# Will this change to a Trainium2 kernel pass its check?

The kernel runs 3 model parts in a row (unet, rnnt, qwen05) on the 8 cores of one Trainium2 chip. It is written with Tile and Bass and kept as a source tree under src/, which a build step joins into one file. The check builds it, runs it in the instruction-level simulator with the race detector on, and compares the outputs with a reference. The source before the change passes.

## The change

~~~diff
--- a/src/common/attend.py
+++ b/src/common/attend.py
@@ -11,7 +11,7 @@
     values: list
     bias: object
     out: object
-def run(k, s, items, p, pt, soft, mask, scores, turns, outs, at, lag, by_act=lambda n: n % 3 != 1, beside=lambda s, step, late: None):
+def run(k, s, items, p, pt, soft, mask, scores, turns, outs, at, lag, by_act=lambda n: n % 3 != 1, fill=None, beside=lambda s, step, late: None):
     nc, banks = k.nc, k.arena.banks
     total = len(items)
     scored, peaks, exps, turned, copied, inverse, mixed, done = ([None] * total for _ in range(8))
@@ -42,6 +42,8 @@
             tiles, w = len(it.values), soft[0:rows, n, :]
             if n >= 2 and turns == outs:
                 s.pe.wait(s.dve, done[n - 2])
+            for _ in range(fill[1] if fill and n == 0 else 0):
+                nc.tensor.matmul(banks(turns[1]), lhsT=k.c.ident[:], rhs=fill[0][:, 0:512], start=True, stop=True)
             s.pe.wait(s.act, exps[n])
             turned[n] = s.pe.up(turn.blocks(k, bank, [p[n % len(p)][0:rows, r * 128 : r * 128 + 128] for r in range(tiles)], rows))
             s.dve.wait(s.act, exps[n])
@@ -55,6 +57,8 @@
             ps, w = banks(outs[n % 2])[0:rows, at : at + 64], soft[0:rows, n, :]
             if n >= 2 and turns != outs:
                 s.pe.wait(s.dve, done[n - 2])
+            for _ in range(fill[2] if fill else 0):
+                nc.tensor.matmul(banks(outs[n % 2])[:, 64:512], lhsT=k.c.ident[:], rhs=fill[0][:, 0:448], start=True, stop=True)
             s.pe.wait(*copied[n])
             mixed[n] = s.pe.up(matmul.accumulate(k, ps, ((pt[n % 2][:, r * rows : r * rows + rows], v) for r, v in enumerate(it.values))))
             s.dve.wait(s.pe, mixed[n])
--- a/src/common/stream.py
+++ b/src/common/stream.py
@@ -48,6 +48,9 @@
                     self.queue.dma_start(out=load.out, in_=load.source).then_inc(sem, 16)
                 counts[sem] = counts.get(sem, 0) + 16 * len(group)
                 done[(sem, counts[sem])] = [t[:] for t in {load.tensor.name: load.tensor for load in group}.values()]
+    def pause(self):
+        with self.tc.tile_critical(done={}):
+            self.queue.wait_ge(self.gate, self.opened)
     def beside(self, loads):
         tensors = {load.tensor.name: load.tensor for load in loads}.values()
         with self.tc.tile_critical(done={(self.landed, 16 * len(loads)): [t[:] for t in tensors]}):
--- a/src/qwen05/config.py
+++ b/src/qwen05/config.py
@@ -9,7 +9,8 @@
 HID = 608
 HT = ((0, 128), (128, 128), (256, 128), (384, 128), (512, 96))
 EPS = 1e-6
-FILL = 8
+FILL = 14
+STEP_FILL = (2, 1)
 ROW, MIX, PART, LANES = 0, 1, 2, 4
 OUT = 8
 FIRST = 640
--- a/src/qwen05/fold.py
+++ b/src/qwen05/fold.py
@@ -12,6 +12,8 @@
         for i in range(2):
             for b in range(2):
                 mm = k.nc.tensor.matmul(h.x[b], lhsT=self.p.fold[:, i, :], rhs=h.parts[i][:, cols[b]], start=False, stop=True, skip_group_check=True)
+                if self.last and i == b == 0:
+                    k.stream.open(mm)
         s.pe.up(mm)
         if self.last:
             for b, (line, copy) in enumerate(((s.dve, k.nc.vector.tensor_copy), (s.act, k.nc.scalar.copy))):
--- a/src/qwen05/heads.py
+++ b/src/qwen05/heads.py
@@ -3,7 +3,7 @@
 from src.qwen05 import config as cf
 class Heads(order.Stage):
     def __init__(self, k, p, h, w, norm=None, behind=False):
-        self.k, self.p, self.h, self.layer, self.norm, self.behind = k, p, h, w.layer, norm, behind
+        self.k, self.p, self.h, self.w, self.norm, self.behind = k, p, h, w, norm, behind
     def items(self):
         p, h, out = self.p, self.h, []
         for n in range(4):
@@ -12,12 +12,12 @@
             keys = [(0, cf.HALF * f.g, f.k[rows, :]) for f in p.halves[: h.g]] + [(0, cf.HALF * h.g, h.k[rows, 0:own])]
             values = [p.halves[r // 2].v[:, r % 2, rows] for r in range(t + 1)]
             q = h.q[rows, t % 2 * 128 : t % 2 * 128 + 128]
-            out.append(attend.Item(q=q, keys=keys, shape=(1, 128 * (t + 1)), masked=True, values=values, bias=p.bv[:, self.layer, rows], out=h.mix[t % 2][:, rows]))
+            out.append(attend.Item(q=q, keys=keys, shape=(1, 128 * (t + 1)), masked=True, values=values, bias=p.bv[:, self.w.layer, rows], out=h.mix[t % 2][:, rows]))
         return out
     def uses(self):
         k, p, h = self.k, self.p, self.h
         psum, known = k.arena.over(0, 2, 4, 6), [x for f in p.halves[: h.g + 1] for x in (f.k, f.v)]
-        parts = dict(pe=[h.q, *known, p.mask, k.c.ident, *p.p, *p.pt, *psum], act=[*psum, h.soft, *p.p, *p.pt], dve=[*psum, h.soft, *p.pt, p.bv])
+        parts = dict(pe=[h.q, self.w.v, *known, p.mask, k.c.ident, *p.p, *p.pt, *psum], act=[*psum, h.soft, *p.p, *p.pt], dve=[*psum, h.soft, *p.pt, p.bv])
         for line, tensors in (self.norm.uses() if self.norm else {}).items():
             parts[line] = parts.get(line, []) + tensors
         return parts
@@ -32,8 +32,9 @@
             if (step, late) in steps:
                 norm.step(s, steps[step, late])
         scores = [k.arena.pairs[x][:, b : b + 1, :] for x in (0, 3) for b in range(2)]
+        fill = (self.w.v[:].rearrange("p t c -> p (t c)"), *cf.STEP_FILL)
         by_act = (lambda n: n % 2 == 1) if norm else (lambda n: n > 1)
-        done = attend.run(k, s, self.items(), p.p, p.pt, h.soft, p.mask[:], scores, (4, 5), (2, 0), 0, 3, by_act, beside)
+        done = attend.run(k, s, self.items(), p.p, p.pt, h.soft, p.mask[:], scores, (4, 5), (2, 0), 0, 3, by_act, fill, beside)
         for t in range(2):
             s.finished(s.dve, done[3 - 2 * t], h.mix[t])
     def send(self):
--- a/src/schedule.py
+++ b/src/schedule.py
@@ -60,6 +60,7 @@
         k.store(0, u.slots, range(6))
         qwen_norm.first(k, q, r.yrows, r)
         qwen_layer.run(k, q, w, in_qwen)
+        k.stream.pause()
         for h in q.halves:
             k.store(2, h.slots, h.tiles)
 
~~~

## Review

The change adds filler matmuls in attend.run, a gate opening in fold.py, and a pause on the stream queue in schedule.py. This look is to find out how the stream counts its gate, which queue it uses, and what the gate wait guards.

~~~text
$ cat -n src/common/stream.py | sed -n '1,75p'
1	from typing import NamedTuple
2	from src.common.arena import BYTES
3	RING = 3
4	PIECE = 340_000
5	class Load(NamedTuple):
6	    tensor: object
7	    out: object
8	    source: object
9	def whole(tensor, source):
10	    return Load(tensor, tensor[:], source)
11	def size(load):
12	    n = BYTES[load.tensor.dtype]
13	    for x in load.out.shape:
14	        n *= x
15	    return n
16	def pieces(load):
17	    n, count = load.out.shape[1], -(-size(load) // PIECE)
18	    step = -(-n // count)
19	    return [Load(load.tensor, load.out[:, x : min(x + step, n)], load.source[:, x : min(x + step, n)]) for x in range(0, n, step)]
20	class Stream:
21	    def __init__(self, k):
22	        self.tc, self.queue = k.tc, k.nc.sync
23	        self.ring = [k.tc.alloc_semaphore(f"load{i}") for i in range(RING)]
24	        self.gate, self.opened, self.turn = k.tc.alloc_semaphore("gate"), 0, 0
25	        self.other, self.landed = k.nc.scalar, k.tc.alloc_semaphore("load_act")
26	    def open(self, inst):
27	        inst.then_inc(self.gate, 1)
28	        self.opened += 1
29	        return self.opened
30	    def send(self, groups, gates=()):
31	        gates, parts = [*gates] + [self.opened] * (len(groups) - len(gates)), []
32	        for gate, group in zip(gates, groups):
33	            if sum(size(load) for load in group) <= PIECE:
34	                parts.append((gate, group))
35	            else:
36	                parts += [(gate, [piece]) for load in group for piece in pieces(load)]
37	        done, counts, passed = {}, {}, 0
38	        with self.tc.tile_critical(done=done):
39	            for gate, group in parts:
40	                if gate > passed:
41	                    self.queue.wait_ge(self.gate, gate)
42	                    passed = gate
43	                sem = self.ring[self.turn % RING]
44	                self.turn += 1
45	                if counts.get(sem):
46	                    self.queue.wait_ge(sem, counts[sem])
47	                for load in group:
48	                    self.queue.dma_start(out=load.out, in_=load.source).then_inc(sem, 16)
49	                counts[sem] = counts.get(sem, 0) + 16 * len(group)
50	                done[(sem, counts[sem])] = [t[:] for t in {load.tensor.name: load.tensor for load in group}.values()]
51	    def beside(self, loads):
52	        tensors = {load.tensor.name: load.tensor for load in loads}.values()
53	        with self.tc.tile_critical(done={(self.landed, 16 * len(loads)): [t[:] for t in tensors]}):
54	            for load in loads:
55	                self.other.dma_start(out=load.out, in_=load.source).then_inc(self.landed, 16)
~~~

The stream queue is nc.sync, and a gate wait is for the cumulative number of opens at build time (lines 26 to 43). This look is to find the order of all stages and sends, and what comes before and after the new pause.

~~~text
$ cat -n src/schedule.py | sed -n '1,80p'
1	from src.common import fill
2	from src.common.kernel import Kernel
3	from src.qwen05 import config as qwen_config
4	from src.qwen05 import layer as qwen_layer
5	from src.qwen05 import load as qwen_load
6	from src.qwen05 import norm as qwen_norm
7	from src.qwen05 import plan as qwen_plan
8	from src.qwen05 import tables as qwen_tables
9	from src.rnnt import layer as rnnt_layer
10	from src.rnnt import load as rnnt_load
11	from src.rnnt import plan as rnnt_plan
12	from src.unet import layer as unet_layer
13	from src.unet import load as unet_load
14	from src.unet import plan as unet_plan
15	def run(tc, ins, outs):
16	    k = Kernel(tc, ins, outs)
17	    u, r, q = unet_plan.Plan(k), rnnt_plan.Plan(k), qwen_plan.Plan(k)
18	    w = [qwen_plan.Weights(k, i) for i in range(2)]
19	    send = k.stream.send
20	    def in_unet(stage):
21	        if stage == "conv1":
22	            send(unet_load.second(k, u) + rnnt_load.w_in(k, r, 0, 3) + qwen_load.mixed(k, w[0], 0, 0))
23	            qwen_tables.fixed(k, q)
24	        elif stage == "norm2":
25	            qwen_tables.vectors(k, q)
26	            qwen_tables.angles(k, q)
27	            rnnt_layer.prepare(k, r)
28	        elif stage == "conv2":
29	            send(rnnt_load.w_in(k, r, 3, 5) + qwen_load.mixed(k, w[0], 0, 1))
30	        elif stage == "heads":
31	            send(unet_load.fourth(k, u) + rnnt_load.second(k, r) + rnnt_load.third(k, r))
32	    def in_qwen(i, stage):
33	        if stage == "start":
34	            fill.run(k, k.arena.pairs[2], r.w_in, qwen_config.FILL)
35	        elif i == 0 and stage == "project a":
36	            send(qwen_load.up(k, w[0], 0)[:1])
37	        elif i == 0 and stage == "project b":
38	            send(qwen_load.up(k, w[0], 0)[1:] + qwen_load.down(k, w[0], 0))
39	        elif i == 0 and stage == "up a":
40	            k.rows(1, q.out1)
41	            send(qwen_load.projections(k, w[1], 1) + qwen_load.mixed(k, w[1], 1, 0) + qwen_load.mixed(k, w[1], 1, 1))
42	        elif i == 0 and stage == "up b":
43	            send(qwen_load.up(k, w[1], 1)[:1])
44	        elif i == 1 and stage == "project a":
45	            send(qwen_load.up(k, w[1], 1)[1:])
46	        elif i == 1 and stage == "project b":
47	            send(qwen_load.down(k, w[1], 1))
48	    with tc.manual_schedule(), k.x.open(u.shared + q.shared):
49	        send(unet_load.first(k, u) + qwen_load.vectors(k, q) + rnnt_load.first(k, r))
50	        k.stream.beside(unet_load.third(k, u))
51	        k.table("Silu")
52	        unet_layer.run(k, u, in_unet, lambda: (rnnt_layer.ahead(k, r), [r.w_back, r.state0, *k.arena.over(4)]))
53	        k.table("Sigmoid")
54	        gates = rnnt_layer.steps(k, r, u.y, u.yrows, u.yout)
55	        unet_layer.send(k, u)
56	        send(rnnt_load.fourth(k, r) + qwen_load.projections(k, w[0], 0), [*gates, gates[-1]])
57	        k.table("Exp")
58	        rnnt_layer.mlp(k, r)
59	        k.x.arrive(hold=True)
60	        k.store(0, u.slots, range(6))
61	        qwen_norm.first(k, q, r.yrows, r)
62	        qwen_layer.run(k, q, w, in_qwen)
63	        for h in q.halves:
64	            k.store(2, h.slots, h.tiles)
~~~

Separately from the schedule, the new fold.py line opens the gate on the first matmul of a Fold that has last set. This look is to find what stands around it: the loop, the up call after it, and the reader of the result.

~~~text
$ cat -n src/qwen05/fold.py | sed -n '1,50p'
1	from src.common import order
2	from src.qwen05 import config as cf
3	class Fold(order.Stage):
4	    def __init__(self, k, p, h, last=False):
5	        self.k, self.p, self.h, self.last = k, p, h, last
6	    def uses(self):
7	        h = self.h
8	        return dict(pe=[self.p.fold, *h.parts, h.bank]) | (dict(dve=[h.bank], act=[h.bank]) if self.last else {})
9	    def emit(self, s):
10	        k, h = self.k, self.h
11	        cols = [slice(b * cf.WIDE, (b + 1) * cf.WIDE) for b in range(2)]
12	        for i in range(2):
13	            for b in range(2):
14	                mm = k.nc.tensor.matmul(h.x[b], lhsT=self.p.fold[:, i, :], rhs=h.parts[i][:, cols[b]], start=False, stop=True, skip_group_check=True)
15	        s.pe.up(mm)
16	        if self.last:
17	            for b, (line, copy) in enumerate(((s.dve, k.nc.vector.tensor_copy), (s.act, k.nc.scalar.copy))):
18	                line.wait(s.pe, s.pe.n)
19	                s.finished(line, line.up(copy(h.h[:, cols[b]], h.x[b])), h.h)
20	    def send(self):
21	        if self.last:
22	            self.k.x.gather([(self.h.lane + cf.ROW, self.h.slots[:], self.h.h[:])], "R t c -> S t R c")
~~~

The change also adds filler matmuls to banks turns[1] and outs[n % 2] in attend.run. This look is to find which waits stand before and after those writes in the unchanged function.

~~~text
$ cat -n src/common/attend.py | sed -n '1,75p'
1	from typing import NamedTuple
2	from concourse import mybir
3	from src.common import matmul
4	from src.common import turn
5	ALU, ACTF, AX = mybir.AluOpType, mybir.ActivationFunctionType, mybir.AxisListType
6	class Item(NamedTuple):
7	    q: object
8	    keys: list
9	    shape: tuple
10	    masked: bool
11	    values: list
12	    bias: object
13	    out: object
14	def run(k, s, items, p, pt, soft, mask, scores, turns, outs, at, lag, by_act=lambda n: n % 3 != 1, beside=lambda s, step, late: None):
15	    nc, banks = k.nc, k.arena.banks
16	    total = len(items)
17	    scored, peaks, exps, turned, copied, inverse, mixed, done = ([None] * total for _ in range(8))
18	    for step in range(total + lag + 1):
19	        n = step
20	        if n < total:
21	            it, ps, rows = items[n], scores[n % len(scores)], items[n].q.shape[1]
22	            (count, width), w = it.shape, soft[0:rows, n, :]
23	            view = ps[0:rows, 0:count, 0:width]
24	            for x, (b, first, keys) in enumerate(it.keys):
25	                more = it.masked and x == len(it.keys) - 1
26	                mm = nc.tensor.matmul(ps[0:rows, b, first : first + keys.shape[1]], lhsT=it.q, rhs=keys, start=True, stop=not more)
27	            if it.masked:
28	                mm = nc.tensor.matmul(ps[:, 0, width - 128 : width], lhsT=k.c.ident[:], rhs=mask, start=False, stop=True)
29	            scored[n] = s.pe.up(mm)
30	            s.dve.wait(s.pe, scored[n])
31	            peaks[n] = s.dve.up(nc.vector.tensor_reduce(out=w[:, 0:1], in_=view, axis=AX.XY, op=ALU.max, negate=True))
32	            beside(s, step, False)
33	            s.act.wait(s.dve, peaks[n])
34	            if n >= len(p):
35	                s.act.wait(s.pe, turned[n - len(p)])
36	            out = p[n % len(p)][0:rows, 0 : width * count].rearrange("p (b c) -> p b c", c=width)
37	            exps[n] = s.act.up(nc.scalar.activation(out=out, in_=view, func=ACTF.Exp, bias=w[:, 0:1], scale=1.0, accum_out=w[:, 1:2]))
38	        beside(s, step, True)
39	        n = step - lag
40	        if 0 <= n < total:
41	            it, bank, rows = items[n], banks(turns[n % 2]), items[n].q.shape[1]
42	            tiles, w = len(it.values), soft[0:rows, n, :]
43	            if n >= 2 and turns == outs:
44	                s.pe.wait(s.dve, done[n - 2])
45	            s.pe.wait(s.act, exps[n])
46	            turned[n] = s.pe.up(turn.blocks(k, bank, [p[n % len(p)][0:rows, r * 128 : r * 128 + 128] for r in range(tiles)], rows))
47	            s.dve.wait(s.act, exps[n])
48	            inverse[n] = s.dve.up(nc.vector.reciprocal(w[:, 2:3], w[:, 1:2]))
49	            line, copy = (s.act, nc.scalar.copy) if by_act(n) else (s.dve, nc.vector.tensor_copy)
50	            line.wait(s.pe, turned[n])
51	            copied[n] = line, line.up(copy(pt[n % 2][:, 0 : tiles * rows], turn.view(bank, 128, tiles * rows)))
52	        n = step - lag - 1
53	        if n >= 0:
54	            it, rows = items[n], items[n].q.shape[1]
55	            ps, w = banks(outs[n % 2])[0:rows, at : at + 64], soft[0:rows, n, :]
56	            if n >= 2 and turns != outs:
57	                s.pe.wait(s.dve, done[n - 2])
58	            s.pe.wait(*copied[n])
59	            mixed[n] = s.pe.up(matmul.accumulate(k, ps, ((pt[n % 2][:, r * rows : r * rows + rows], v) for r, v in enumerate(it.values))))
60	            s.dve.wait(s.pe, mixed[n])
61	            s.dve.wait(s.dve, inverse[n])
62	            done[n] = s.dve.up(nc.vector.scalar_tensor_tensor(out=it.out, in0=ps, scalar=w[:, 2:3], in1=it.bias, op0=ALU.mult, op1=ALU.add))
63	    return done
~~~

The change makes Heads keep the weight plan w and fill from w.v. This look is to find which tensors Heads declares per engine, and what norm steps run beside the attention.

~~~text
$ cat -n src/qwen05/heads.py | sed -n '1,50p'
1	from src.common import attend
2	from src.common import order
3	from src.qwen05 import config as cf
4	class Heads(order.Stage):
5	    def __init__(self, k, p, h, w, norm=None, behind=False):
6	        self.k, self.p, self.h, self.layer, self.norm, self.behind = k, p, h, w.layer, norm, behind
7	    def items(self):
8	        p, h, out = self.p, self.h, []
9	        for n in range(4):
10	            j, t = n % 2, h.tiles[1 - n // 2]
11	            rows, own = slice(j * cf.HEAD, (j + 1) * cf.HEAD), 128 * (t % 2 + 1)
12	            keys = [(0, cf.HALF * f.g, f.k[rows, :]) for f in p.halves[: h.g]] + [(0, cf.HALF * h.g, h.k[rows, 0:own])]
13	            values = [p.halves[r // 2].v[:, r % 2, rows] for r in range(t + 1)]
14	            q = h.q[rows, t % 2 * 128 : t % 2 * 128 + 128]
15	            out.append(attend.Item(q=q, keys=keys, shape=(1, 128 * (t + 1)), masked=True, values=values, bias=p.bv[:, self.layer, rows], out=h.mix[t % 2][:, rows]))
16	        return out
17	    def uses(self):
18	        k, p, h = self.k, self.p, self.h
19	        psum, known = k.arena.over(0, 2, 4, 6), [x for f in p.halves[: h.g + 1] for x in (f.k, f.v)]
20	        parts = dict(pe=[h.q, *known, p.mask, k.c.ident, *p.p, *p.pt, *psum], act=[*psum, h.soft, *p.p, *p.pt], dve=[*psum, h.soft, *p.pt, p.bv])
21	        for line, tensors in (self.norm.uses() if self.norm else {}).items():
22	            parts[line] = parts.get(line, []) + tensors
23	        return parts
24	    def emit(self, s):
25	        k, p, h, norm = self.k, self.p, self.h, self.norm
26	        for line, n in h.ready if self.behind else ():
27	            s.pe.wait(line, n)
28	        steps = {(0, False): 1, (1, True): 2} if norm else {}
29	        if norm:
30	            norm.step(s, 0)
31	        def beside(s, step, late):
32	            if (step, late) in steps:
33	                norm.step(s, steps[step, late])
34	        scores = [k.arena.pairs[x][:, b : b + 1, :] for x in (0, 3) for b in range(2)]
35	        by_act = (lambda n: n % 2 == 1) if norm else (lambda n: n > 1)
36	        done = attend.run(k, s, self.items(), p.p, p.pt, h.soft, p.mask[:], scores, (4, 5), (2, 0), 0, 3, by_act, beside)
37	        for t in range(2):
38	            s.finished(s.dve, done[3 - 2 * t], h.mix[t])
39	    def send(self):
40	        k, h = self.k, self.h
41	        if self.norm:
42	            self.norm.send()
43	        k.x.scatter([(h.lane + cf.MIX, h.mixes[16 * t : 16 * t + 16, :, :], h.mix[t][:]) for t in (1, 0)], "R (S s) d -> S s R d")
~~~

The filler reads w.v, whose place in memory is set in plan.py. This look is to find its shape and the region it is put in.

~~~text
$ cat -n src/qwen05/plan.py | sed -n '1,75p'
1	from src.common.arena import BF16, F32
2	from src.qwen05 import config as cf
3	class Weights:
4	    def __init__(self, k, i):
5	        put = k.arena.region(f"qwen weights {i}")
6	        self.layer = i
7	        self.q, self.k, self.v = (put(f"q{i}_w{n}", [128, 7, 128], BF16) for n in "qkv")
8	        self.o = put(f"q{i}_wo", [128, 7, cf.C], BF16)
9	        self.gate, self.up = put(f"q{i}_wg", [128, 7, cf.HID], BF16), put(f"q{i}_wu", [128, 7, cf.HID], BF16)
10	        self.down = put(f"q{i}_wd", [128, 5, cf.C], BF16)
11	class Half:
12	    def __init__(self, k, put, first, shared, slots, g):
13	        self.g, self.tiles, self.lane = g, (2 * g, 2 * g + 1), cf.LANES * g
14	        name = lambda n: f"q{'ab'[g]}_{n}"
15	        [self.bank], at = k.arena.over(cf.X), 2 * cf.ROWS * g
16	        self.span, self.rows = slice(at, at + 2 * cf.ROWS), [slice(at + cf.ROWS * b, at + cf.ROWS * (b + 1)) for b in range(2)]
17	        self.both, self.x = k.arena.banks(cf.X)[self.span, 0 : cf.WIDE], [k.arena.banks(cf.X)[x, 0 : cf.WIDE] for x in self.rows]
18	        self.h, self.cols = put(name("h"), [cf.ROWS, cf.C], BF16), put(name("cols"), [128, cf.KT, cf.ROWS], BF16)
19	        self.sq, self.norm = put(name("sq"), [128, cf.WIDE], BF16), put(name("norm"), [128, 4], F32)
20	        self.ht = first(name("ht"), [128, 8, cf.KT, cf.ROWS], BF16)
21	        self.raw = [put(name(f"raw{i}"), [128, cf.HALF], BF16) for i in range(2)]
22	        self.t1 = [put(name(f"t1{i}"), [128, cf.HALF], BF16) for i in range(2)]
23	        self.t2 = [put(name(f"t2{i}"), [128, cf.HALF], BF16) for i in range(2)]
24	        self.q, self.k = put(name("q"), [128, cf.HALF], BF16), put(name("k"), [128, cf.HALF], BF16)
25	        self.vt, self.v = put(name("vt"), [128, cf.HALF], BF16), put(name("v"), [128, 2, 128], BF16)
26	        self.soft = put(name("soft"), [128, 4, 4], F32)
27	        self.mix = [put(name(f"mix{t}"), [128, 128], BF16) for t in range(2)]
28	        self.mixes, self.mixt = shared(name("mixes"), [cf.ROWS, 8, 128], BF16), put(name("mixt"), [128, 7, cf.ROWS], BF16)
29	        self.hid = put(name("hid"), [128, 5, cf.HALF], BF16)
30	        self.part = [put(name(f"part{t}"), [128, cf.C], BF16) for t in range(2)]
31	        self.parts = [shared(name(f"parts{t}"), [128, cf.C], BF16) for t in range(2)]
32	        self.slots = slots(name("slots"), [cf.ROWS, 8, cf.C], BF16)
33	        self.shared = [self.ht, self.mixes, *self.parts, self.slots]
34	class Plan:
35	    def __init__(self, k):
36	        put = k.arena.region("tables")
37	        self.mask, self.perm = put("q_mask", [128, 128], BF16), put("q_perm", [128, 128], BF16)
38	        self.same, self.fold = put("q_same", [128, 16], F32), put("q_fold", [128, 2, cf.ROWS], BF16)
39	        self.cos, self.sin = put("q_cos", [128, cf.T], BF16), put("q_sin", [128, cf.T], BF16)
40	        self.bv = put("q_bv", [128, 2, 128], BF16)
41	        self.rows, self.cols = put("q_rows", [4 + 4 * cf.KT, 128], BF16), put("q_cols", [128, 4 + 4 * cf.KT], F32)
42	        self.gains = self.cols[:, 4:].rearrange("p (n t) -> p n t", t=cf.KT)
43	        put = k.arena.region("angles")
44	        self.angles = [put(f"q_angle{i}", [128, 4, 32], BF16) for i in range(2)]
45	        self.angles4 = [put(f"q_angle4{i}", [128, 4, 4, 32], BF16) for i in range(2)]
46	        places = [k.arena.region(f"qwen half {g}") for g in range(2)]
47	        put = places[1]
48	        self.p = [put(f"q_p{i}", [128, 512], BF16) for i in range(4)]
49	        self.pt = [put(f"q_pt{i}", [128, 512], BF16) for i in range(2)]
50	        self.sg = [put(f"q_sg{i}", [128, cf.HALF], F32) for i in range(2)]
51	        others = [k.arena.region(f"qwen {name}") for name in ("first", "shared", "slots")]
52	        out = k.arena.region("rnnt out")
53	        self.halves = [Half(k, place, *others, g) for g, place in enumerate(places)]
54	        self.out1 = [out(f"q_out1{t}", [128, cf.FIRST], BF16) for t in range(4)]
55	        self.shared = [*self.out1, *(t for h in self.halves for t in h.shared)]
~~~

w.v has 7 times 128 columns, so both filler slices fit. Hazards so far: w.v bytes overwritten by a later load, fillers in banks 5, 2 and 0, the gate count moved by the fold, and the paused sync queue. The memory map is not yet known. This look is to find in the arena file where each region lies and which regions share bytes with the qwen weights.

~~~text
$ cat -n src/common/arena.py | sed -n '1,80p'
1	from concourse import mybir
2	F32, BF16 = mybir.dt.float32, mybir.dt.bfloat16
3	BYTES = {F32: 4, BF16: 2}
4	BANK = 512
5	KB = 1024
6	SIZE = 207 * KB + 512
7	REGIONS = {
8	    "consts": (0, 1.75),
9	    "tables": (1.75, 12.5),
10	    "unet weights": (12.5, 27.5),
11	    "rnnt rows": (12.5, 15.25),
12	    "qwen first": (15.25, 22.5),
13	    "rnnt weights": (27.5, 109),
14	    "unet gathers": (54, 62),
15	    "unet convs": (62, 68.5),
16	    "qwen weights 1": (27.5, 70.5),
17	    "qwen half 0": (70.75, 97.75),
18	    "qwen shared": (97.75, 109),
19	    "qwen half 1": (109, 141.5),
20	    "unet work": (109, 145.5),
21	    "rnnt work": (109, 141.5),
22	    "rnnt vectors": (145.5, 151.5),
23	    "rnnt state": (165.5, 166.25),
24	    "rnnt out": (22.5, 27.5),
25	    "unet slots": (151.75, 161.75),
26	    "qwen weights 0": (162, 205),
27	    "zeros": (162, 164),
28	    "unet more": (164, 165.5),
29	    "angles": (205, 207.5),
30	    "unet out": (205, 206.25),
31	    "qwen slots": (162, 190),
32	}
33	class Arena:
34	    def __init__(self, tc):
35	        self.nc = tc.nc
36	        self.slab = self.nc.alloc_sbuf_tensor("arena", [128, SIZE], mybir.dt.uint8)
37	        self.base = self.nc.sbuf_base - SIZE
38	        sizes = {0: 2, 2: 1, 3: 1, 4: 2, 6: 2}
39	        self.psum = {n: self.nc.alloc_psum_tensor(f"banks{n}", [128, count, BANK], F32) for n, count in sizes.items()}
40	        self.pairs = {n // 2: self.psum[n] for n in (0, 4, 6)}
41	    def banks(self, n):
42	        return self.psum[n][:, 0, :] if n in self.psum else self.psum[n - 1][:, 1, :]
43	    def over(self, *banks):
44	        return [t for n, t in self.psum.items() if not banks or {n, n + t.shape[1] - 1} & set(banks)]
45	    def region(self, name):
46	        return Region(self, *(int(kb * KB) for kb in REGIONS[name]))
47	class Region:
48	    def __init__(self, arena, at, end):
49	        self.arena, self.at, self.end = arena, at, end
50	    def __call__(self, name, shape, dtype):
51	        size = BYTES[dtype]
52	        for n in shape[1:]:
53	            size *= n
54	        at, self.at = self.at, self.at + -(-size // 32) * 32
55	        assert at % 32 == 0 and self.at <= self.end, (name, self.at / KB, self.end / KB)
56	        return self.arena.nc.alloc_sbuf_tensor_at(name, list(shape), dtype, offset=self.arena.base + at)
~~~

Fold and Heads are built on order.Stage; they list tensors in uses and in calls of s.finished. This look is to find how a stage turns them into waits and how counts are kept.

~~~text
$ cat -n src/common/order.py | sed -n '1,80p'
1	from contextlib import contextmanager
2	class Line:
3	    def __init__(self, tc, engine, name):
4	        self.engine, self.sem, self.n = engine, tc.alloc_semaphore(name), 0
5	    def up(self, inst):
6	        inst.then_inc(self.sem, 1)
7	        self.n += 1
8	        return self.n
9	    def wait(self, other, n):
10	        if n > 0:
11	            self.engine.wait_ge(other.sem, n)
12	    def own(self):
13	        self.wait(self, self.n)
14	class Lines:
15	    def __init__(self, tc):
16	        nc = tc.nc
17	        self.pe, self.act, self.dve = Line(tc, nc.tensor, "pe"), Line(tc, nc.scalar, "act"), Line(tc, nc.vector, "dve")
18	        self.pool = Line(tc, nc.gpsimd, "pool")
19	        self.early = []
20	    def finished(self, line, n, *tensors):
21	        self.early.append((line, n, tensors))
22	@contextmanager
23	def section(k, **uses):
24	    done, lines = {}, k.lines
25	    lines.early = []
26	    for name in uses:
27	        getattr(lines, name).n = 0
28	    with k.tc.tile_critical(done=done):
29	        yield lines
30	        for line, n, tensors in [(getattr(lines, e), getattr(lines, e).n, t) for e, t in uses.items()] + lines.early:
31	            done.setdefault((line.sem, n), []).extend(t[:] for t in tensors)
32	def joined(k, *stages):
33	    uses = {}
34	    for stage in stages:
35	        for line, tensors in stage.uses().items():
36	            uses[line] = uses.get(line, []) + tensors
37	    with section(k, **uses) as s:
38	        for stage in stages:
39	            stage.emit(s)
40	    for stage in stages:
41	        stage.send()
42	class Stage:
43	    def __init__(self, k):
44	        self.k = k
45	    def uses(self):
46	        return {}
47	    def send(self):
48	        pass
49	class Table(Stage):
50	    def __init__(self, k, func):
51	        self.k, self.func = k, func
52	    def emit(self, s):
53	        self.k.table(self.func)
~~~

The order of the qwen stages is set by qwen_layer.run. This grep with every line of that file is to find in which order project, heads, mixed, up, down and fold run for both halves and layers.

~~~text
$ grep -rnE .+ src/qwen05/layer.py
1:from src.common.order import Table, joined
2:from src.qwen05.down import Down
3:from src.qwen05.fold import Fold
4:from src.qwen05.heads import Heads
5:from src.qwen05.mixed import Mixed
6:from src.qwen05.norm import Norm
7:from src.qwen05.project import Project
8:from src.qwen05.up import Up
9:FIRST, LAST = slice(0, 3), slice(3, 5)
10:BANK = 2
11:def run(k, p, weights, during):
12:    a, b = p.halves
13:    during(0, "start")
14:    for i, w in enumerate(weights):
15:        if i == 0:
16:            joined(k, Project(k, p, a, w), Heads(k, p, a, w, behind=True))
17:            during(i, "project a")
18:        else:
19:            joined(k, Project(k, p, a, w))
20:            during(i, "project a")
21:            joined(k, Fold(k, p, b), Heads(k, p, a, w, Norm(k, p, b, 2, BANK)))
22:        joined(k, Project(k, p, b, w))
23:        during(i, "project b")
24:        joined(k, Mixed(k, a, w), Heads(k, p, b, w, Norm(k, p, a, 2 * i + 1, BANK)))
25:        k.table("Silu")
26:        joined(k, Up(k, p, a, w, FIRST))
27:        during(i, "up a")
28:        joined(k, Mixed(k, b, w), Up(k, p, a, w, LAST, Norm(k, p, b, 2 * i + 1, BANK)), Down(k, a, w))
29:        joined(k, Up(k, p, b, w, FIRST))
30:        during(i, "up b")
31:        joined(k, Fold(k, p, a, last=i == 1), Up(k, p, b, w, LAST, None if i else Norm(k, p, a, 2, BANK)), Table(k, "Exp"), Down(k, b, w))
32:    joined(k, Fold(k, p, b, last=True))
~~~

Norm beside Heads is given BANK 2 (layer.py lines 10, 21, 24), the same bank outs[0] that the filler of item 0 writes before its wait on copied[0]. This look is to find who writes and reads that bank in each norm step and which waits follow.

~~~text
$ cat -n src/qwen05/norm.py | sed -n '1,80p'
1	from concourse import mybir
2	from src.common import order
3	from src.common import roots
4	from src.common import turn
5	from src.qwen05 import config as cf
6	ALU, ACTF = mybir.AluOpType, mybir.ActivationFunctionType
7	class Norm:
8	    def __init__(self, k, p, h, gain, bank):
9	        self.k, self.p, self.h, self.gain, self.bank = k, p, h, gain, bank
10	    def uses(self):
11	        k, h, psum = self.k, self.h, self.k.arena.over(self.bank)
12	        return dict(pe=[h.h, k.c.ident, *psum], act=[h.bank, h.sq, h.norm, h.h], dve=[h.bank, h.norm, h.h, self.p.cols, *psum], pool=[h.norm, k.c.neg_half])
13	    def step(self, s, step):
14	        v, h, n = self.k.nc.vector, self.h, self.h.norm
15	        if step == 0:
16	            s.act.wait(s.pe, s.pe.n)
17	            s.dve.wait(s.act, s.act.up(self.k.nc.scalar.activation(
18	                out=h.sq[h.span, :], in_=h.both, func=ACTF.Square, scale=cf.C**-0.5, accum_out=n[h.span, 0:1])))
19	            for b in range(2):
20	                s.dve.up(v.tensor_copy(n[h.rows[b], 1:2], n[h.rows[1 - b], 0:1]))
21	            s.dve.own()
22	            s.pool.wait(s.dve, s.dve.up(v.tensor_scalar(
23	                out=n[h.span, 2:3], in0=n[h.span, 0:1], scalar1=n[h.span, 1:2], scalar2=cf.EPS, op0=ALU.add, op1=ALU.add)))
24	            self.rooted = roots.inverse(self.k, s, n[h.span, 3:4], n[h.span, 2:3], h.span.start)
25	        elif step == 1:
26	            s.dve.wait(s.pool, self.rooted)
27	            s.act.wait(s.pool, self.rooted)
28	            scale = [n[rows, 3:4] for rows in h.rows]
29	            self.scaled = [(s.dve, s.dve.up(v.tensor_scalar_mul(h.h[:, 0 : cf.WIDE], h.x[0], scale[0])))]
30	            self.scaled.append((s.act, s.act.up(self.k.nc.scalar.activation(out=h.h[:, cf.WIDE :], in_=h.x[1], func=ACTF.Copy, scale=scale[1]))))
31	        elif step == 2:
32	            for line, count in self.scaled:
33	                s.pe.wait(line, count)
34	            ps = self.k.arena.banks(self.bank)
35	            s.dve.wait(s.pe, s.pe.up(turn.blocks(self.k, ps, [h.h[:, t * 128 : t * 128 + 128] for t in range(cf.KT)], cf.ROWS)))
36	            ps = turn.view(ps, 128, cf.KT * cf.ROWS).rearrange("p (k s) -> p k s", s=cf.ROWS)
37	            gain = self.p.gains[:, self.gain, :].unsqueeze(2).broadcast_to([128, cf.KT, cf.ROWS])
38	            s.finished(s.dve, s.dve.up(v.tensor_tensor(out=h.cols[:], in0=ps, in1=gain, op=ALU.mult)), h.cols)
39	    def send(self):
40	        send(self.k, self.h)
41	def send(k, h, hold=False):
42	    k.x.gather([(h.lane + cf.ROW, h.ht[:].rearrange("p r k s -> p r (k s)"), h.cols[:].rearrange("p k s -> p (k s)"))], "R p f -> S p R f", hold)
43	def first(k, p, rows, work):
44	    nc, v, n, twice = k.nc, k.nc.vector, work.w, slice(0, cf.C - cf.FIRST)
45	    psum = k.arena.over(2)
46	    pe = [rows, work.scaled, k.c.ident, *psum, *k.arena.over(cf.X)]
47	    with order.section(k, act=[rows, work.sq, n], pe=pe, dve=[rows, work.sq, work.scaled, n, p.cols, *psum], pool=[n, k.c.neg_half]) as s:
48	        s.act.up(nc.scalar.activation(out=work.sq[:, twice.stop :], in_=rows[:, twice.stop :], func=ACTF.Square, scale=cf.C**-0.5, accum_out=n[:, 0:1]))
49	        s.dve.up(v.scalar_tensor_tensor(out=work.sq[:, twice], in0=rows[:, twice], scalar=2.0 / cf.C, in1=rows[:, twice], op0=ALU.mult, op1=ALU.mult, accum_out=n[:, 1:2]))
50	        s.dve.wait(s.act, s.act.n)
51	        s.dve.own()
52	        s.pool.wait(s.dve, s.dve.up(v.tensor_scalar(out=n[:, 2:3], in0=n[:, 0:1], scalar1=n[:, 1:2], scalar2=cf.EPS, op0=ALU.add, op1=ALU.add)))
53	        for h in p.halves:
54	            mine = k.c.ident[0:64, 32 * h.g : 32 * h.g + 32]
55	            for b, at, part in ((0, 0, slice(0, cf.WIDE)), (1, 0, slice(cf.WIDE, cf.FIRST)), (1, cf.FIRST - cf.WIDE, twice)):
56	                out = h.x[b][:, at : at + part.stop - part.start]
57	                s.pe.up(nc.tensor.matmul(out, lhsT=mine, rhs=rows[:, part], start=at == 0, stop=True, skip_group_check=True))
58	        s.dve.wait(s.pool, roots.inverse(k, s, n[:, 3:4], n[:, 2:3]))
59	        s.pe.wait(s.dve, s.dve.up(v.tensor_scalar_mul(work.scaled[:], rows[:], n[:, 3:4])))
60	        s.dve.wait(s.pe, s.pe.up(turn.blocks(k, k.arena.banks(2), [work.scaled[:, t * 128 : t * 128 + 128] for t in range(cf.FIRST // 128)], 64)))
61	        ps = turn.view(k.arena.banks(2), 128, cf.FIRST // 2).rearrange("p (k s) -> p k s", s=64)
62	        for h in p.halves:
63	            for lo, hi in ((0, 5), (5, 7)):
64	                gain = p.gains[:, 0, lo:hi].unsqueeze(2).broadcast_to([128, hi - lo, cf.ROWS])
65	                done = s.dve.up(v.tensor_tensor(out=h.cols[:, lo:hi, :], in0=ps[:, 0 : hi - lo, 32 * h.g : 32 * h.g + 32], in1=gain, op=ALU.mult))
66	            s.finished(s.dve, done, h.cols)
67	    for h in p.halves:
68	        send(k, h, hold=h.g == 1)
69	    k.x.gather([(cf.OUT, p.out1[t][:], rows[16 * t : 16 * t + 16, :]) for t in range(4)], "R s c -> S (R s) c")
~~~

Heads calls norm step 0 before attend.run, norm step 1 at attend step 0 early and norm step 2 at attend step 1 late. This look is to find which engine opens the gate in qwen05/project.py, and how w.v is declared there.

~~~text
$ cat -n src/qwen05/project.py | sed -n '1,60p'
1	from concourse import mybir
2	from src.common import matmul
3	from src.common import order
4	from src.common.arena import BF16
5	from src.qwen05 import config as cf
6	ACTF = mybir.ActivationFunctionType
7	def by_core(t):
8	    return t.rearrange("p (r i s) -> p r i s", r=8, i=2)
9	def by_token(t):
10	    return t.rearrange("p (i r s) -> p r i s", i=2, r=8)
11	class Project(order.Stage):
12	    def __init__(self, k, p, h, w):
13	        self.k, self.p, self.h, self.w = k, p, h, w
14	    def uses(self):
15	        k, p, h, w = self.k, self.p, self.h, self.w
16	        rope = [*h.raw, *h.t1, *h.t2, h.q, h.k, p.cos, p.sin]
17	        pe = [w.q, w.k, w.v, h.ht, h.vt, p.perm, k.c.ident, *h.raw, *k.arena.over(2, 4, 6)]
18	        return dict(pe=pe, act=[*h.raw, p.cols, h.vt, h.v, *k.arena.over(2, 6)], dve=[*k.arena.over(4), *rope])
19	    def emit(self, s):
20	        k, p, h, w = self.k, self.p, self.h, self.w
21	        nc, v, pairs, at = k.nc, k.nc.vector, k.arena.pairs, slice(h.g * cf.HALF, (h.g + 1) * cf.HALF)
22	        qk, swapped, vt = pairs[3], pairs[2], k.arena.banks(2)
23	        turned = vt.bitcast(BF16)[:, 2 * cf.HALF : 3 * cf.HALF]
24	        def product(out, wt, tiles=range(cf.KT), gate=False):
25	            for t in tiles:
26	                mm = nc.tensor.matmul(out, lhsT=wt[:, t, :], rhs=h.ht[:, :, t, :], start=t == 0, stop=t == cf.KT - 1)
27	                if gate and t == 0:
28	                    k.stream.open(mm)
29	            return mm
30	        def swap(j):
31	            s.pe.wait(s.act, raw[j])
32	            s.dve.wait(s.pe, s.pe.up(nc.tensor.matmul(swapped[:, j, 0 : cf.HALF], lhsT=p.perm[:], rhs=h.raw[j][:], start=True, stop=True)))
33	            s.dve.wait(s.dve, s.dve.up(v.tensor_mul(h.t2[j][:], swapped[:, j, 0 : cf.HALF], p.sin[:, at])))
34	            s.dve.up(v.tensor_add(by_token((h.k if j else h.q)[:]), by_core(h.t1[j][:]), by_core(h.t2[j][:])))
35	        raw = []
36	        for j, wt in enumerate((w.q, w.k)):
37	            ps = qk[:, j, 0 : cf.HALF]
38	            s.act.wait(s.pe, s.pe.up(product(ps, wt, gate=j == 0)))
39	            bias = p.cols[:, 2 * w.layer + j : 2 * w.layer + j + 1]
40	            raw.append(s.act.up(nc.scalar.activation(out=h.raw[j][:], in_=ps, func=ACTF.Identity, scale=1.0 if j else 0.125, bias=bias)))
41	            s.dve.wait(s.act, raw[j])
42	            s.dve.up(v.tensor_mul(h.t1[j][:], h.raw[j][:], p.cos[:, at]))
43	            if j == 0:
44	                continue
45	            swap(0)
46	            product(vt[:, 0 : cf.HALF], w.v, range(4))
47	            swap(1)
48	        s.act.wait(s.pe, s.pe.up(product(vt[:, 0 : cf.HALF], w.v, range(4, cf.KT))))
49	        s.pe.wait(s.act, s.act.up(nc.scalar.copy(by_token(h.vt[:]), by_core(vt[:, 0 : cf.HALF]))))
50	        for r in range(2):
51	            mm = nc.tensor.transpose(turned[:, r * 128 : r * 128 + 128], h.vt[:, r * 128 : r * 128 + 128], k.c.ident[:])
52	        s.act.wait(s.pe, s.pe.up(mm))
53	        h.ready = [(s.dve, s.dve.n), (s.act, s.act.up(nc.scalar.copy(h.v[:].rearrange("p r c -> p (r c)"), turned)))]
~~~

Norm step 2 lets DVE read bank 2 (norm.py lines 35 to 38) after peaks[1], while the filler of item 0 writes bank 2 columns 64 to 511 with PE having waited for exps[1]. This look is to find where turn.view places the 7 times 32 columns.

~~~text
$ grep -rnE .+ src/common/turn.py
1:from src.common.arena import BF16
2:def blocks(k, bank, sources, width):
3:    ps = bank.bitcast(BF16)
4:    for i, src in enumerate(sources):
5:        p, q = src.shape
6:        last = k.nc.tensor.transpose(ps[0:q, i * width : i * width + p], src, k.c.ident[0:p, 0:p])
7:    return last
8:def view(bank, rows, cols):
9:    return bank.bitcast(BF16)[0:rows, 0:cols]
~~~

turn.view starts at column 0 and is BF16, so 7 times 32 columns end at F32 column 112, inside the filler's 64 to 511. Between norm step 2 and the filler, PE waits for exps[0] and exps[1] (attend.py line 45). With the PE waits of Heads now read, does the filler of item 0 in bank 2 collide with DVE's norm read there?

## Verdict

1. The change adds filler matmuls to attend.run, a gate opening in each of the two Folds with last=True and a sync-queue pause before the last stores.
2. Gate: fold.py opens on a PE matmul and pause waits for the total count. Fold's gather is issued before the pause. A deadlock is unlikely.
3. w.v: 896 columns cover both slices and Heads now lists w.v. The slots region shares bytes with weights 0, but only the last Folds gather into slots; the order across cores was not traced to the end.
4. Bank 5: in layer 0 Heads of half a waits for h.ready (heads.py 26 to 27) after Project. Bank 0: PE has waited for exps[0] before the filler of item 1. Items 2 and 3 wait for done[n - 2].
5. Bank 2, item 0: Norm step 2 runs at (1, True), and DVE reads columns 0 to 111 (7 * 32 BF16 columns) after peaks[1] (norm.py 35 to 38). Before, mixed[0] waited for copied[0], a DVE copy later in DVE's order. Now the filler writes columns 64 to 511 before that wait. PE has waited for exps[0] and exps[1], which need peaks[1] at most.
6. Nothing read orders that DVE read with the filler. This weighs most: data race.

Forecast: data race.

## The check

~~~text
tile_stack_unet_rnnt_qwen05.py: 47 modules, 1544 lines
E   concourse.bass_interp.WorkerRaceCondition: Worker process crashed during simulation: 1 (exit code 1), 2 (exit code 1), 3 (exit code 1), 4 (exit code 1), 5 (exit code 1), 7 (exit code 1)
E   Worker 1 raised bass_rust.PsumBankConflict: PSUM bank conflict (core 0): PE WRITE(banks2) and the earlier DVE READ(banks2) both use PSUM bank 2, partitions 0-31, and nothing orders them: the earlier instruction is DVE instruction #192 and engine PE is only synchronized with DVE instructions through #191. Two engines may not access one 2048-byte PSUM bank within the same 32-partition quadrant at the same time, reads included and whether or not their bytes overlap (here partitions 0-127 on DVE and 0-127 on PE): the bank is one single-ported RAM per partition and the hardware does not arbitrate. On trn2 the NEFF runs to completion and NRT reports TRAINIUM_NC_ERROR_TYPE_PSUM_COLLISION (NRT_EXEC_COMPLETED_WITH_ERR, code 1004), a colliding read can return corrupted data and a colliding Activation or DVE write is mostly dropped; measured for every pairing of a PE write, an Activation read or write and a DVE read or write in one block, clean across quadrants and across banks. Order the two with a semaphore wait, or put them on different banks. (neuron-cc's scheduler fences such pairs, in
E   Prior Instruction I-2448 : DVE TensorTensor wait:S[collective_0_88]>=112 out=[dt.bfloat16@timed_kernel/qa_cols_225_set:[[224, 128], [1, 224]]] in=[dt.bfloat16@banks2_set:[[1024, 128], [1, 224]], dt.float32@timed_kernel/q_cols_211_set+11:[[32, 128], [1, 7], [0, 32]]] op=AluOpType.mult  update:S[dve]++1 layer=timed_kernel
E   Current Instruction I-2483 :  PE Matmult out=[dt.float32@banks2_set+64:[[512, 128], [1, 448]]] in=[dt.bfloat16@timed_kernel/q0_wv_282_set:[[896, 128], [1, 448]], dt.bfloat16@timed_kernel/ident_95_set:[[128, 128], [1, 128]]] start_tensor_calc=True stop_tensor_calc=True tile_size=(128, 128) tile_position=(0, 0)  layer=timed_kernel
E   Prior READ AP: PhysicalAccessPattern(ap=[[1024, 128], [1, 224]], offset=0, dtype=dt.bfloat16, dynamic_ap_info=None, memref='banks2', memsetref='banks2_set', shape_register=None, bass_ap=None)
E   Current WRITE AP: PhysicalAccessPattern(ap=[[512, 128], [1, 448]], offset=64, dtype=dt.float32, dynamic_ap_info=None, memref='banks2', memsetref='banks2_set', shape_register=None, bass_ap=None)
E   Prior Instruction Traceback:
E     File "test_sim_stack_unet_rnnt_qwen05.py", line 1161, in test_tile_stack_unet_rnnt_qwen05
E       _rtest()
E     File "test_sim_stack_unet_rnnt_qwen05.py", line 867, in test_tile_stack_unet_rnnt_qwen05
E       _ret = tile_stack_unet_rnnt_qwen05_kernel(tc, ins, outs)
E     File "src/main.py:6, in tile_stack_unet_rnnt_qwen05_kernel
E       schedule__run(tc, ins, outs)
E     File "src/schedule.py:62, in schedule__run
E       qwen05_layer__run(k, q, w, in_qwen)
E     File "src/qwen05/layer.py:24, in qwen05_layer__run
E       common_order__joined(k, qwen05_mixed__Mixed(k, a, w), qwen05_heads__Heads(k, p, b, w, qwen05_norm__Norm(k, p, a, 2 * i + 1, qwen05_layer__BANK)))
E     File "src/common/order.py:39, in common_order__joined
E       stage.emit(s)
E     File "src/qwen05/heads.py:37, in emit
E       done = common_attend__run(k, s, self.items(), p.p, p.pt, h.soft, p.mask[:], scores, (4, 5), (2, 0), 0, 3, by_act, fill, beside)
E     File "src/common/attend.py:38, in common_attend__run
E       beside(s, step, True)
E     File "src/qwen05/heads.py:33, in beside
E       norm.step(s, steps[step, late])
E     File "src/qwen05/norm.py:38, in step
E       s.finished(s.dve, s.dve.up(v.tensor_tensor(out=h.cols[:], in0=ps, in1=gain, op=qwen05_norm__ALU.mult)), h.cols)
E   Current Instruction Traceback:
E     File "test_sim_stack_unet_rnnt_qwen05.py", line 1161, in test_tile_stack_unet_rnnt_qwen05
E       _rtest()
E     File "test_sim_stack_unet_rnnt_qwen05.py", line 867, in test_tile_stack_unet_rnnt_qwen05
E       _ret = tile_stack_unet_rnnt_qwen05_kernel(tc, ins, outs)
E     File "src/main.py:6, in tile_stack_unet_rnnt_qwen05_kernel
E       schedule__run(tc, ins, outs)
E     File "src/schedule.py:62, in schedule__run
E       qwen05_layer__run(k, q, w, in_qwen)
E     File "src/qwen05/layer.py:24, in qwen05_layer__run
E       common_order__joined(k, qwen05_mixed__Mixed(k, a, w), qwen05_heads__Heads(k, p, b, w, qwen05_norm__Norm(k, p, a, 2 * i + 1, qwen05_layer__BANK)))
E     File "src/common/order.py:39, in common_order__joined
E       stage.emit(s)
...
E       done = common_attend__run(k, s, self.items(), p.p, p.pt, h.soft, p.mask[:], scores, (4, 5), (2, 0), 0, 3, by_act, fill, beside)
E     File "src/common/attend.py:61, in common_attend__run
E       nc.tensor.matmul(banks(outs[n % 2])[:, 64:512], lhsT=k.c.ident[:], rhs=fill[0][:, 0:448], start=True, stop=True)
E   (The other workers' errors are in this exception's `raised`, and on stderr.)
1 failed
~~~

## Finding the cause

The output answered yes: PE's filler of q0_wv into bank 2 collides with DVE's norm read, synchronized one DVE instruction short (#191 of #192). This grep is to find which callers pass fill, and the exact filler and inverse lines now in src.

~~~text
$ grep -rnE 'attend\.run\(|fill\[|inverse\[n\]|, fill, beside' src
src/qwen05/heads.py:37:        done = attend.run(k, s, self.items(), p.p, p.pt, h.soft, p.mask[:], scores, (4, 5), (2, 0), 0, 3, by_act, fill, beside)
src/common/attend.py:45:            for _ in range(fill[1] if fill and n == 0 else 0):
src/common/attend.py:46:                nc.tensor.matmul(banks(turns[1]), lhsT=k.c.ident[:], rhs=fill[0][:, 0:512], start=True, stop=True)
src/common/attend.py:50:            inverse[n] = s.dve.up(nc.vector.reciprocal(w[:, 2:3], w[:, 1:2]))
src/common/attend.py:60:            for _ in range(fill[2] if fill else 0):
src/common/attend.py:61:                nc.tensor.matmul(banks(outs[n % 2])[:, 64:512], lhsT=k.c.ident[:], rhs=fill[0][:, 0:448], start=True, stop=True)
src/common/attend.py:65:            s.dve.wait(s.dve, inverse[n])
src/unet/heads.py:26:        counts = attend.run(k, s, items(p), p.p, p.pt, p.soft, None, [k.arena.pairs[n] for n in (0, 3, 2)], (2, 3), (2, 3), 448, 2, beside=beside)
~~~

A cure needs the order of DVE lines around the filler of the mixing. This look is to find which DVE count of item 0 stands after the norm step and before the copy, and where a PE wait can go.

~~~text
$ cat -n src/common/attend.py | sed -n '36,68p'
36	            out = p[n % len(p)][0:rows, 0 : width * count].rearrange("p (b c) -> p b c", c=width)
37	            exps[n] = s.act.up(nc.scalar.activation(out=out, in_=view, func=ACTF.Exp, bias=w[:, 0:1], scale=1.0, accum_out=w[:, 1:2]))
38	        beside(s, step, True)
39	        n = step - lag
40	        if 0 <= n < total:
41	            it, bank, rows = items[n], banks(turns[n % 2]), items[n].q.shape[1]
42	            tiles, w = len(it.values), soft[0:rows, n, :]
43	            if n >= 2 and turns == outs:
44	                s.pe.wait(s.dve, done[n - 2])
45	            for _ in range(fill[1] if fill and n == 0 else 0):
46	                nc.tensor.matmul(banks(turns[1]), lhsT=k.c.ident[:], rhs=fill[0][:, 0:512], start=True, stop=True)
47	            s.pe.wait(s.act, exps[n])
48	            turned[n] = s.pe.up(turn.blocks(k, bank, [p[n % len(p)][0:rows, r * 128 : r * 128 + 128] for r in range(tiles)], rows))
49	            s.dve.wait(s.act, exps[n])
50	            inverse[n] = s.dve.up(nc.vector.reciprocal(w[:, 2:3], w[:, 1:2]))
51	            line, copy = (s.act, nc.scalar.copy) if by_act(n) else (s.dve, nc.vector.tensor_copy)
52	            line.wait(s.pe, turned[n])
53	            copied[n] = line, line.up(copy(pt[n % 2][:, 0 : tiles * rows], turn.view(bank, 128, tiles * rows)))
54	        n = step - lag - 1
55	        if n >= 0:
56	            it, rows = items[n], items[n].q.shape[1]
57	            ps, w = banks(outs[n % 2])[0:rows, at : at + 64], soft[0:rows, n, :]
58	            if n >= 2 and turns != outs:
59	                s.pe.wait(s.dve, done[n - 2])
60	            for _ in range(fill[2] if fill else 0):
61	                nc.tensor.matmul(banks(outs[n % 2])[:, 64:512], lhsT=k.c.ident[:], rhs=fill[0][:, 0:448], start=True, stop=True)
62	            s.pe.wait(*copied[n])
63	            mixed[n] = s.pe.up(matmul.accumulate(k, ps, ((pt[n % 2][:, r * rows : r * rows + rows], v) for r, v in enumerate(it.values))))
64	            s.dve.wait(s.pe, mixed[n])
65	            s.dve.wait(s.dve, inverse[n])
66	            done[n] = s.dve.up(nc.vector.scalar_tensor_tensor(out=it.out, in0=ps, scalar=w[:, 2:3], in1=it.bias, op0=ALU.mult, op1=ALU.add))
67	    return done
~~~

Those lines showed the answer: inverse[0] (attend.py line 50) comes after the norm's read and before the copy of item 0 in DVE's order; heads.py line 37 alone passes fill. Does a PE wait for inverse[0] ahead of the filler cure the conflict?

The message names a PE write of banks2 at column 64, source q0_wv (attend.py line 61), against DVE's read of banks2 in Norm step 2 (norm.py line 38), in Heads of half b (layer.py line 24). DVE issues peaks[1], then that read, then peaks[2], peaks[3], inverse[0] and copied[0]. At step 4 PE has waited for exps[0] and exps[1], and exps[1] needs peaks[1] at most, so PE is synchronized through DVE instruction #191 while the read is #192. Before the change, the first later PE write of bank 2 was mixed[0], behind the wait for copied[0], which follows the read on DVE. The loop that the change adds at lines 60 to 61 puts a write of the same bank ahead of that wait, and item 0 has no done[n - 2] to wait for.

~~~diff
--- a/src/common/attend.py
+++ b/src/common/attend.py
@@ -57,6 +57,8 @@
             ps, w = banks(outs[n % 2])[0:rows, at : at + 64], soft[0:rows, n, :]
             if n >= 2 and turns != outs:
                 s.pe.wait(s.dve, done[n - 2])
+            if fill and n == 0:
+                s.pe.wait(s.dve, inverse[n])
             for _ in range(fill[2] if fill else 0):
                 nc.tensor.matmul(banks(outs[n % 2])[:, 64:512], lhsT=k.c.ident[:], rhs=fill[0][:, 0:448], start=True, stop=True)
             s.pe.wait(*copied[n])
~~~

The check likely passes. PE waits for inverse[0], which DVE finishes after the norm's read of bank 2, and the filler still precedes the wait for copied[0]. No cycle arises. The pause and the fold's gate are likely sound.

~~~text
tile_stack_unet_rnnt_qwen05.py: 47 modules, 1546 lines
Relative error of output 0 in the simulator: 2.671e-03
Relative error of output 1 in the simulator: 3.643e-03
Relative error of output 2 in the simulator: 4.241e-03
1 passed
~~~

## Why

In src/common/attend.py the change puts filler matmuls into banks(outs[n % 2]) ahead of PE's wait for copied[n]. For item 0 that bank is bank 2, which DVE, with Norm beside Heads, reads in Norm step 2 (src/qwen05/norm.py line 38) after peaks[1]. PE's last wait before that filler was for exps[1], which needs peaks[1] but not the read. The failed run reported PsumBankConflict on banks2: PE was synchronized with DVE through #191, and the read was #192. Adding one PE wait for inverse[0] ahead of the filler, with the rest of the change kept, made the check pass.

With Norm beside Heads, PE's first bank 2 write after that read held behind a wait for a later DVE count (copied[0] before the change, inverse[0] in the fix), and failed when the last wait ahead was for exps[1].

Read before the verdict: src/common/stream.py:1-75, src/schedule.py:1-80, src/qwen05/fold.py:1-50, src/common/attend.py:1-75, src/qwen05/heads.py:1-50, src/qwen05/plan.py:1-75, src/common/arena.py:1-80, src/common/order.py:1-80, src/qwen05/norm.py:1-80, src/qwen05/project.py:1-60.
